# Will this change to a Trainium2 kernel pass its check?

The kernel runs 4 model parts in a row (falcon, t5enc, olmo, t5dec) on the 8 cores of one Trainium2 chip. It is written with Tile and Bass and kept as a source tree under src/, which a build step joins into one file. The check builds it, runs it in the instruction-level simulator with the race detector on, and compares the outputs with a reference. The source before the change passes.

## The change

~~~diff
--- a/src/common/exchange.py
+++ b/src/common/exchange.py
@@ -10,12 +10,10 @@
     ht = k.put(spot, [P, CORES, count * BLOCK], BF)
     gather(k, ht, hown, [(lo * BLOCK, min(lo + step, count) * BLOCK) for lo in range(0, count, step)])
     return ht
+LANES = 3
 def scatter_rows(k, dst, src):
-    with k.tc.collective(replica_groups=GROUP, shared_outs=[dst], sems=1, stream=k.channel) as cc:
+    k.lanes[0] += 1
+    with k.tc.collective(replica_groups=GROUP, shared_outs=[dst], sems=1, stream=(k.channel, k.lanes[0] % LANES)) as cc:
         inc = cc.remote_dma_broadcast_einops(dst, src, remote_sem=cc.sems[0], rearrange="R (S t) f -> S (R t) f", sizes={"t": SHARE})
         cc.wait_inc(cc.sems[0], inc, acquire=[dst])
-def gather_rows(k, dram, src):
-    with k.tc.collective(replica_groups=GROUP, shared_outs=[dram], sems=1, stream=k.channel) as cc:
-        inc = cc.remote_dma_broadcast_einops(dram, src, remote_sem=cc.sems[0], repeat="R p f -> S (R p) f")
-        cc.wait_inc(cc.sems[0], inc, acquire=[dram])
 
--- /dev/null
+++ b/src/common/first.py
@@ -0,0 +1,33 @@
+from concourse import mybir
+from concourse.libnrt import ArmIdentity
+from concourse.replica_groups import get_cc_xor_peer_info
+from src.common.dims import CORES, GROUP
+ARMS = 128
+ENGINES = 2
+def route(arm):
+    rank = arm.logical % CORES
+    peer = get_cc_xor_peer_info(arm.logical, rank, node_id_4=arm.node_id_4)
+    return rank, peer, peer.peer_dma_mask
+def engine_masks():
+    common = [0xFFFF] * CORES
+    for i in range(ARMS):
+        rank, _, mask = route(ArmIdentity(i, n=ARMS))
+        common[rank] &= mask
+    masks = []
+    for rank, mask in enumerate(common):
+        bits = [i for i in range(16) if mask >> i & 1]
+        masks.append(sum(1 << bits[(ENGINES * rank + j) % len(bits)] for j in range(ENGINES)))
+    return masks
+def send(k, dram, src):
+    masks = engine_masks()
+    with k.tc.collective(replica_groups=GROUP, shared_outs=[dram[:, :, :]], sems=1, stream="first") as cc:
+        for arm in k.tc.SwitchCoreId([mybir.EngineType.Pool], n=ARMS):
+            rank, peer, _ = route(arm)
+            cc.remote_dma(dram[rank], src, remote_sem=cc.sems[0], pid=peer.peer_pid, routing_id=peer.peer_routing_id, dma_engine_mask=masks[rank])
+            if rank == 0:
+                cc.wait_inc(cc.sems[0], CORES * ENGINES, acquire=[dram[:, :, :]])
+def on_first(k, emit):
+    for arm in k.tc.SwitchCoreId([mybir.EngineType.Pool], n=ARMS):
+        if arm.logical % CORES == 0:
+            emit()
+
--- a/src/common/kernel.py
+++ b/src/common/kernel.py
@@ -5,7 +5,7 @@
     def __init__(self, tc, ins, outs, sbuf, psum):
         self.tc, self.nc, self.ins, self.outs = tc, tc.nc, ins, outs
         self.pe, self.act, self.dve, self.pool, self.sp = tc.nc.tensor, tc.nc.scalar, tc.nc.vector, tc.nc.gpsimd, tc.nc.sync
-        self.arena, self.turns = Arena(sbuf, psum), [0]
+        self.arena, self.turns, self.lanes = Arena(sbuf, psum), [0], [0]
         self.shared = {}
         self.stage, self.banks, self.channel = "start", None, None
         self.consts = self.vectors = self.sends = self.receives = None
--- a/src/common/publish.py
+++ b/src/common/publish.py
@@ -1,11 +1,13 @@
+from src.common import first
 from src.common.chains import idle
 from src.common.dims import BF, CORES, D, P, SHARE
-from src.common.exchange import gather_rows
 def steps(k, y, part, out, name):
     every = k.nc.dram_tensor(name, [CORES, part.size, D], BF)
-    gather_rows(k, every[:, :, :].rearrange("r p f -> (r p) f"), y[part.rows, :])
+    first.send(k, every, y[part.rows, :])
     yield idle(30.0, True)
-    for j, block in enumerate(part.blocks):
-        dst = out[block * P : (block + 1) * P, :].rearrange("(r t) f -> r t f", t=SHARE)
-        k.pool.dma_start(out=dst, in_=every[:, j * SHARE : (j + 1) * SHARE, :])
+    def store():
+        for j, block in enumerate(part.blocks):
+            dst = out[block * P : (block + 1) * P, :].rearrange("(r t) f -> r t f", t=SHARE)
+            k.pool.dma_start(out=dst, in_=every[:, j * SHARE : (j + 1) * SHARE, :])
+    first.on_first(k, store)
 
~~~

## Review

The diff replaces, in scatter_rows, the stream k.channel by a pair of k.channel and a rotating lane, and adds the stream "first" for the output sends. Which lines of src/ set or use channel, call scatter_rows, gather_rows or publish, and open other collectives?

~~~text
$ grep -rnE 'channel|scatter_rows|gather_rows|publish|collective\(|stream=|SwitchCoreId' src
src/common/flip.py:2:def rows_to_channels(k, xn, part, gain=None, bias=None):
src/common/partial.py:3:from src.common.exchange import scatter_rows
src/common/partial.py:20:                    scatter_rows(k, got[:, j, :], piece[:])
src/common/publish.py:3:from src.common.exchange import gather_rows
src/common/publish.py:6:    gather_rows(k, every[:, :, :].rearrange("r p f -> (r p) f"), y[part.rows, :])
src/common/stream.py:50:def by_channel(w):
src/common/consts.py:32:    pool.affine_select(out=tile, in_=tile, pattern=pattern, base=base, channel_multiplier=per_partition, compare_op=op, fill=fill)
src/common/exchange.py:4:    with k.tc.collective(replica_groups=GROUP, shared_outs=[dst[:]], sems=len(pieces), stream=k.channel) as cc:
src/common/exchange.py:13:def scatter_rows(k, dst, src):
src/common/exchange.py:14:    with k.tc.collective(replica_groups=GROUP, shared_outs=[dst], sems=1, stream=k.channel) as cc:
src/common/exchange.py:17:def gather_rows(k, dram, src):
src/common/exchange.py:18:    with k.tc.collective(replica_groups=GROUP, shared_outs=[dram], sems=1, stream=k.channel) as cc:
src/common/renew.py:12:    hown = flip.rows_to_channels(k, xn, part, gain, bias)
src/common/kernel.py:10:        self.stage, self.banks, self.channel = "start", None, None
src/common/kernel.py:13:    def at(self, stage, banks=None, channel=None):
src/common/kernel.py:15:        here.stage, here.banks, here.channel = stage, banks or self.banks, channel or self.channel
src/t5dec/config.py:3:from src.common.stream import by_channel, by_row
src/t5dec/config.py:12:        yield name, by_channel(ins["t5dec_" + name]), "tiles", "stream"
src/t5dec/config.py:16:        yield name, by_channel(w(name)), "tiles", "early"
src/t5dec/config.py:18:    yield "w_cq", by_channel(w("w_cq")), "tiles", "stream"
src/t5dec/config.py:21:        yield name, by_channel(w(name)), "tiles", "stream"
src/t5dec/layer.py:1:from src.common import glu, norms, proj, publish, residual
src/t5dec/layer.py:13:    yield fork(Side(publish.steps(k.at("d_in", HIGH, "publish"), x, OLMO, k.outs[2], "y2"), True))
src/t5dec/layer.py:28:    yield from publish.steps(k, y, DEC, k.outs[3], "y3")
src/olmo/config.py:3:from src.common.stream import by_channel, by_row
src/olmo/config.py:13:        yield name, by_channel(w(name)), "tiles", "early"
src/olmo/config.py:17:            yield f"{name}{lo // 256}", by_channel(w(name))[:, :, lo : lo + 256], "tiles", "stream"
src/olmo/layer.py:1:from src.common import glu, norms, publish, residual
src/olmo/layer.py:16:    yield fork(Side(publish.steps(k.at("o_in", HIGH, "publish"), x, OLMO, k.outs[1], "y1_main"), True))
src/falcon/config.py:3:from src.common.stream import by_channel, by_row
src/falcon/config.py:13:        yield name, by_channel(w(name)), "tiles", "stream"
src/falcon/config.py:15:    yield "w_up", by_channel(w("w_up")), "tiles", "stream"
src/falcon/layer.py:1:from src.common import norms, publish, residual, rows
src/falcon/layer.py:58:    yield fork(Side(publish.steps(k, k.shared["y0"], FALCON_TAIL, k.outs[0], "y0_tail"), True))
src/falcon/alibi.py:12:        k.pool.iota(gap[:, h, :], pattern=[[1, WIDTH]], base=-OFFSET, channel_multiplier=-1, allow_small_or_imprecise_dtypes=True)
src/t5enc/config.py:3:from src.common.stream import by_channel, by_row
src/t5enc/config.py:14:        yield name, by_channel(w(name)), "tiles", "early"
src/t5enc/config.py:16:    yield "w_gate", by_channel(w("w_gate")), "tiles", "rewind"
src/t5enc/config.py:17:    yield "w_up", by_channel(w("w_up")), "tiles", "stream"
src/t5enc/layer.py:1:from src.common import glu, norms, publish, residual
(42 lines in all)
~~~

The grep printed scatter_rows called at src/common/partial.py:20, into got[:, j, :] from piece, and the collective in exchange.py:4 on k.channel. In partial.py, where do got and piece lie, and what is done before and after each send?

~~~text
$ cat -n src/common/partial.py | sed -n '1,45p'
1	from src.common.chains import busy, idle
2	from src.common.dims import BANK, BF, D, F32, P, SHARE
3	from src.common.exchange import scatter_rows
4	from src.common.proj import COLUMN, accumulate
5	FLIGHT = 8.0
6	class PartialRows:
7	    def __init__(self, k, part, lhs, w, k_tiles, take, bias=None):
8	        self.k, self.part, self.lhs, self.w, self.k_tiles, self.take, self.bias = k, part, lhs, w, k_tiles, take, bias
9	        self.arriving = []
10	    def groups(self, pair, banks):
11	        k, (first, count) = self.k, pair
12	        got = k.receives.next([P, count, D], BF)
13	        for j in range(count):
14	            piece = k.sends.next([P, D], BF)
15	            for n in range(D // BANK):
16	                out = banks.next([P, BANK], F32)
17	                accumulate(k, out[:], [(self.lhs(i, first + j), self.w.part(i, n * BANK, (n + 1) * BANK)) for i in range(self.k_tiles)])
18	                k.copy(piece[:, n * BANK : (n + 1) * BANK], out[:])
19	                if n == D // BANK - 1:
20	                    scatter_rows(k, got[:, j, :], piece[:])
21	                    if j == count - 1:
22	                        self.arriving.append((pair, got))
23	                yield busy(self.k_tiles * BANK * COLUMN)
24	    def adds(self, banks):
25	        k, ((first, count), got) = self.k, self.arriving.pop(0)
26	        rows = slice(first * SHARE, (first + count) * SHARE)
27	        for n in range(D // BANK):
28	            cols = slice(n * BANK, (n + 1) * BANK)
29	            out = banks.next([P, BANK], F32)
30	            terms = [(k.consts.sel[:, first + j, rows], got[:, j, cols]) for j in range(count)]
31	            if self.bias is not None:
32	                terms.append(self.bias(n, SHARE * count))
33	            accumulate(k, out[rows, :], terms)
34	            self.take(rows, cols, out)
35	            yield busy(len(terms) * BANK * COLUMN)
36	    def run(self, banks):
37	        for pair in self.part.pairs():
38	            yield from self.groups(pair, banks)
39	            if len(self.arriving) > 1:
40	                yield from self.adds(banks)
41	        yield from self.finish(banks)
42	    def finish(self, banks):
43	        while self.arriving:
44	            yield idle(FLIGHT, True)
45	            for _, us, _ in self.adds(banks):
~~~

The same grep showed collectives with stream= and sems=, in exchange.py. Which lines of lib/concourse give the stream argument its meaning, and limit its number or type?

~~~text
$ grep -rnE stream lib/concourse
(library or docs, not printed)
~~~

partial.py:12-20 showed got from k.receives and piece from k.sends, each piece sent after two or more copies; the second grep pointed to lib/concourse/bass.py:1300-1302, 1456 and 1724-1768. Where does the collective implementation use SETS_IN_TURN or a stream for its barriers?

~~~text
$ grep -rnE 'SETS_IN_TURN|def collective|def remote_dma|_barrier_monotonic|stream: |stream ==|stream is|\(.*, stream\)|isinstance\(stream' lib/concourse
(library or docs, not printed)
~~~

The first grep left open what docs say of named streams. Which pages of docs/ describe the collective, its stream and SwitchCoreId?

~~~text
$ grep -rnE 'named stream|stream=|collective\(|SwitchCoreId|remote_dma' docs
(library or docs, not printed)
~~~

The last two greps pointed to lib/concourse/bass.py:811 and 1300-1303 and to docs/trainium-docs/programming-models/02-tile.md:87. Where are Tile's collective, its remote_dma and its wait_inc, and the rule by which one stream's collectives take barrier sets?

~~~text
$ grep -rnE 'def (collective|remote_dma|wait_inc|SwitchCoreId|_collective[a-z_]*|_barrier[a-z_]*|get_cc_xor_peer_info)\(|SETS_IN_TURN|shared_outs:|issue-order token' lib/concourse
(library or docs, not printed)
~~~

The first grep showed publish.steps used at src/olmo/layer.py:16 with the channel "publish", and src/olmo/layer.py importing publish. Which tiles are y there, and what runs beside that side chain?

~~~text
$ cat -n src/olmo/layer.py | sed -n '1,40p'
1	from src.common import glu, norms, publish, residual
2	from src.common.attention import Attention
3	from src.common.chains import Side, fork, idle, join
4	from src.common.dims import ACT, ALU, BF, D, F32, P
5	from src.common.heads_out import HeadsOut
6	from src.common.parts import OLMO
7	from src.common.plan import HIGH, LOW, narrow
8	from src.common.renew import normed
9	from src.olmo import qkv
10	from src.olmo import config as c
11	from src.olmo.config import Columns
12	ROWS = OLMO.rows
13	def main(k, x, before, late):
14	    k = k.at("o_in", HIGH, "main")
15	    ht = yield from normed(k, x, OLMO, None, c.EPS, None)
16	    yield fork(Side(publish.steps(k.at("o_in", HIGH, "publish"), x, OLMO, k.outs[1], "y1_main"), True))
17	    gain, turns = qkv.parameters(k)
18	    k = k.at("o_qkv", HIGH)
19	    q, keys, v = yield from qkv.steps(k, ht, gain, turns)
20	    yield join(before[0])
21	    k = k.at("o_attn", HIGH)
22	    gains = gain_row(k, "olmo_g_a2")
23	    mixt, x1 = k.put("mixt", [P, 2, c.TOKENS], BF), k.put("xo", [P, D], F32)
24	    out = HeadsOut(k, OLMO, mixt, k.stream.use("olmo.w_o"), residual.keep_in(k, x1), k.ring())
25	    heads = Attention(k, narrow(HIGH), c.HEAD, q, keys, v, lambda qb: qb + 1, lambda h, qb: k.consts.causal[:, (1 - qb) * P :], c.SCALE, out.done)
26	    yield from out.beside(heads.steps(OLMO.blocks))
27	    k = k.at("o_out", HIGH)
28	    yield from out.rest(k.ring())
29	    add_normed(k, x, x1, gains, x1)
30	    xb = k.put("xn", [P, D], BF)
31	    k.dve.tensor_copy(xb[ROWS, :], x1[ROWS, :])
32	    yield idle(9.0)
33	    ht = yield from normed(k, xb, OLMO, None, c.EPS, None)
34	    yield join(before[1])
35	    k = k.at("o_mlp", HIGH)
36	    late(k)
37	    gains = gain_row(k, "olmo_g_m2")
38	    total = k.put("total", [P, D], F32)
39	    weights = (Columns(k.stream, "w_gate"), Columns(k.stream, "w_up"), k.stream.use("olmo.w_down"))
40	    yield from glu.Glu(k, ACT.Silu, c.OWN_HIDDEN // P, ht, OLMO, "hid", residual.keep_in(k, total), weights).steps()
~~~

olmo/layer.py:13-19 showed a forked side chain sending x in channel "publish" beside qkv; the first grep showed y1_main with y0_tail, y2 and y3. The def grep pointed to lib/concourse/tile.py:2266. What does its text say of streams, of issue order and of cores that do not wait?

~~~text
$ cat -n lib/concourse/tile.py | sed -n '2266,2345p'
(library or docs, not printed)
~~~

The same grep pointed to lib/concourse/tile.py:1854, 1873, 1914 and 1978 for keys and tokens. How do a pair stream and a named stream get barrier semaphores and issue-order tokens, and what does that order leave free between two streams?

~~~text
$ cat -n lib/concourse/tile.py | sed -n '1935,2014p'
(library or docs, not printed)
~~~

tile.py:2337-2341 showed that, for given replica groups, every further stream takes on its first use another set of barrier semaphores (two with alternate_barrier_sems, not used here), with an id and a Pool register for each, which are not given back, and 1984-1995 a token for each barrier set where no entry= is given, as here, so nothing there ties two lanes. How many channels does src/ set, and where are the sends and receives rings and the number of collective semaphores made?

~~~text
$ grep -rnE 'receives|sends|\.at\(|collective|PartialRows\(|TileContext|semaphore' src
src/schedule.py:24:    k.sends, k.receives = k.slots("ysend", 4096, 2), k.at("f_attn").slots("yrecv", 8192, 2)
src/schedule.py:26:    own = falcon.inputs(k.at("f_in"))
src/common/heads_out.py:7:        self.rows = PartialRows(k, part, lambda i, slot: mixt[:, i, SLOTS[slot] * P : (SLOTS[slot] + 1) * P], w, 2, take, bias)
src/common/partial.py:12:        got = k.receives.next([P, count, D], BF)
src/common/partial.py:14:            piece = k.sends.next([P, D], BF)
src/common/exchange.py:4:    with k.tc.collective(replica_groups=GROUP, shared_outs=[dst[:]], sems=len(pieces), stream=k.channel) as cc:
src/common/exchange.py:14:    with k.tc.collective(replica_groups=GROUP, shared_outs=[dst], sems=1, stream=k.channel) as cc:
src/common/exchange.py:18:    with k.tc.collective(replica_groups=GROUP, shared_outs=[dram], sems=1, stream=k.channel) as cc:
src/common/glu.py:28:        yield from PartialRows(self.k, self.part, lhs, self.w_down, self.tiles, self.take).run(self.banks)
src/common/kernel.py:11:        self.consts = self.vectors = self.sends = self.receives = None
src/common/kernel.py:12:        self.stream = Stream(self.at("start"), self.sp)
src/t5dec/layer.py:11:    k = k.at("d_in", HIGH, "main")
src/t5dec/layer.py:13:    yield fork(Side(publish.steps(k.at("d_in", HIGH, "publish"), x, OLMO, k.outs[2], "y2"), True))
src/t5dec/layer.py:14:    k = k.at("d_self", HIGH)
src/t5dec/layer.py:21:    k = k.at("d_cross", HIGH)
src/t5dec/layer.py:25:    k = k.at("d_mlp", HIGH)
src/t5dec/memory.py:14:    k = k.at("start", (0, 1, 2, 3))
src/olmo/layer.py:14:    k = k.at("o_in", HIGH, "main")
src/olmo/layer.py:16:    yield fork(Side(publish.steps(k.at("o_in", HIGH, "publish"), x, OLMO, k.outs[1], "y1_main"), True))
src/olmo/layer.py:18:    k = k.at("o_qkv", HIGH)
src/olmo/layer.py:21:    k = k.at("o_attn", HIGH)
src/olmo/layer.py:27:    k = k.at("o_out", HIGH)
src/olmo/layer.py:35:    k = k.at("o_mlp", HIGH)
src/falcon/layer.py:16:    k = k.at("f_in", HIGH, "main")
src/falcon/layer.py:21:    k = k.at("f_qkv", LOW)
src/falcon/layer.py:25:    k = k.at("f_attn", LOW)
src/falcon/layer.py:37:    k = k.at("f_out", LOW)
src/falcon/layer.py:41:    k = k.at("f_mlp", LOW)
src/falcon/layer.py:46:    k = k.at("f_out", HIGH, "tail")
src/falcon/layer.py:53:    k = k.at("f_out", HIGH, "tail")
src/falcon/layer.py:56:    k = k.at("f_mlp", LOW)
src/falcon/mlp.py:19:    yield from PartialRows(k, part, lhs, w_down, TILES, take, bias).run(banks)
src/t5enc/layer.py:13:    k = k.at("e_in", HIGH, "main")
src/t5enc/layer.py:15:    yield fork(Side(publish.steps(k.at("e_in", HIGH, "publish"), x, FALCON_MAIN, k.outs[0], "y0_main"), True))
src/t5enc/layer.py:17:    k = k.at("e_qkv", HIGH)
src/t5enc/layer.py:20:    k = k.at("e_attn", HIGH)
src/t5enc/layer.py:32:    k = k.at("e_out", HIGH)
src/t5enc/layer.py:36:    k = k.at("e_mlp", HIGH)
src/t5enc/layer.py:43:    k = k.at("e_out", LOW, "tail")
src/t5enc/layer.py:50:    k = k.at("e_out", LOW, "tail")
(42 lines in all)
~~~

Still open from the def grep, which pointed to lib/concourse/tile.py:1108: by how much does one remote_dma raise the remote semaphore for its engine mask, which arms may skip the wait, and does the send of an arm hold its source and its destination in the tile order?

~~~text
$ cat -n lib/concourse/tile.py | sed -n '1108,1187p'
(library or docs, not printed)
~~~

tile.py:1156-1157 gave, for the fused form, one increment per engine of the mask, and 1121-1122, for a send without local_sem, a local completion that releases the source; skipped waits stay unshown. schedule.py:24 makes the ysend and yrecv rings with argument 2. The olmo file imports src/common/plan.py: where does the plan place these rings, y and x, and who shares the bytes?

~~~text
$ cat -n src/common/plan.py | sed -n '1,80p'
1	KB = 1024
2	STAGES = (
3	    "start f_in f_qkv f_attn f_out f_mlp e_in e_qkv e_attn e_out e_mlp "
4	    "o_in o_qkv o_attn o_out o_mlp d_in d_self d_cross d_mlp"
5	).split()
6	CONST, ROWS, CROSS, HT, QKV, WORK, Y, STREAM, TOP = (n * KB for n in (0, 6, 26, 34, 66, 82, 123, 147, 207))
7	def _all(offset, size):
8	    return [(offset, size, "start", "d_mlp")]
9	def _at(*places):
10	    return [(offset, int(size * KB), *when.split()) for offset, size, when in places]
11	def _attn(offset, size):
12	    return _at(*((offset, size, when) for when in ("f_attn f_out", "e_attn e_out", "o_attn o_attn", "d_self d_cross")))
13	def _heads(offset, small):
14	    return _at((offset, 4, "f_qkv f_out"), (offset, 4, "e_qkv e_out"), (small, 1, "o_qkv o_attn"), (small, 1, "d_self d_cross"))
15	SPOTS = {
16	    "ident": _all(CONST, 256),
17	    "sel": _all(CONST + 256, 2048),
18	    "pick": _all(CONST + 2304, 256),
19	    "causal": _all(CONST + 2560, 512),
20	    "eps": _all(CONST + 3072, 32),
21	    "vecs": _all(CONST + 3104, 992),
22	    "stat": _all(CONST + 4096, 2048),
23	    "x": _all(ROWS, 8 * KB),
24	    "xn": _all(ROWS + 8 * KB, 4 * KB),
25	    "hown": _all(ROWS + 12 * KB, 4 * KB),
26	    "yrow": _all(ROWS + 16 * KB, 4 * KB),
27	    "kc": _all(CROSS, 4 * KB),
28	    "vc": _all(CROSS + 4 * KB, 4 * KB),
29	    "ht": _at((HT, 32, "start f_attn"), (HT, 24, "f_out e_qkv"), (HT, 8, "e_out d_mlp")),
30	    "ht2": _at((HT + 24 * KB, 8, "f_out e_in"), (HT + 8 * KB, 16, "e_out o_out")),
31	    "natural": _at((HT + 24 * KB, 8, "o_in d_self")),
32	    "qt": _heads(QKV, QKV + 9 * KB),
33	    "kt": _heads(QKV + 4 * KB, QKV + 10 * KB),
34	    "v": _heads(QKV + 8 * KB, QKV + 11 * KB),
35	    "vt": _at((QKV + 12 * KB, 4, "f_qkv f_qkv"), (QKV + 12 * KB, 4, "e_qkv e_qkv")),
36	    "hid": _at((QKV, 12, "f_mlp f_mlp"), (QKV, 4, "e_mlp e_mlp"), (QKV, 4, "o_mlp o_mlp"), (QKV, 4, "d_mlp d_mlp")),
37	    "hid2": _at((QKV + 12 * KB, 4, "f_mlp e_in"), (QKV + 4 * KB, 5, "e_mlp o_out")),
38	    "memt": _at((WORK, 16, "start f_qkv")),
39	    "memt2": _at((Y, 16, "start f_qkv")),
40	    "mrow": _at((QKV, 16, "start f_in")),
41	    "s": _attn(WORK, 8),
42	    "p": _attn(WORK + 8 * KB, 4),
43	    "pt": _attn(WORK + 12 * KB, 4),
44	    "mix": _attn(WORK + 16 * KB, 1),
45	    "mixt": _at(*((WORK + 20 * KB, 4, when) for when in ("f_attn f_out", "e_attn e_out", "o_attn o_out", "d_self d_cross"))),
46	    "band": _at((WORK + 24 * KB, 16, "start f_out"), (WORK + 24 * KB, 12, "e_qkv e_out")),
47	    "rope": _at((WORK + 24 * KB, 8, "o_in o_qkv")),
48	    "turned": _at((WORK + 32 * KB, 4, "o_qkv o_qkv")),
49	    "spin": _at((QKV + 12 * KB, 4, "o_qkv o_qkv")),
50	    "junk": _at((QKV, 1, "o_qkv o_qkv")),
51	    "total": _at((HT + 8 * KB, 8, "o_mlp o_mlp")),
52	    "gains": _at((WORK + 24 * KB, 4, "o_attn o_mlp")),
53	    "xo": _at((WORK + 28 * KB, 8, "o_attn o_mlp")),
54	    "brow": _at((WORK + 40 * KB, 1, "start e_in")),
55	    "gate": _at(*((WORK + 36 * KB, 4, when) for when in ("e_mlp o_out", "o_mlp d_mlp"))),
56	    "ysend": _at((Y + 16 * KB, 8, "start d_mlp")),
57	    "yrecv": _at((Y, 16, "f_attn d_mlp")),
58	    "stream": _all(STREAM, TOP - STREAM),
59	    "early": _at((WORK, 24, "f_mlp e_qkv"), (WORK, 24, "e_mlp o_qkv"), (WORK, 24, "o_mlp d_in")),
60	    "late": _at((WORK + 24 * KB, 8, "f_mlp e_in")),
61	}
62	def check():
63	    at = {s: i for i, s in enumerate(STAGES)}
64	    live = [(name, o, o + n, at[a], at[b]) for name, spots in SPOTS.items() for o, n, a, b in spots]
65	    for i, (name, lo, hi, a, b) in enumerate(live):
66	        assert lo % 32 == 0 and hi <= TOP and a <= b, name
67	        for other, lo2, hi2, a2, b2 in live[:i]:
68	            assert hi <= lo2 or hi2 <= lo or b < a2 or b2 < a, f"{name} and {other} share bytes"
69	LOW, HIGH = (0, 1, 2, 3), (4, 5, 6, 7)
70	class AttentionBanks:
71	    def __init__(self, scores, probs, mix, proj):
72	        self.scores, self.probs, self.mix, self.proj = scores, probs, mix, proj
73	WIDE = AttentionBanks((0, 2), (4, 5), 6, (7,))
74	def narrow(half):
75	    return AttentionBanks(half[:1], half[2:3], half[3], half)
~~~

plan.py:56-57 and schedule.py:24 answered the placement of the rings: ysend is two slots of 4 KB and yrecv two of 8 KB, and check() at 62-68 refuses shared bytes between names in one stage; who writes yrow was not shown. Left open are the skipped waits on cores other than the first of the group, and the exact supply of Pool registers. Does the changed kernel pass the check?

## Verdict

1. The change spreads the scatter collectives over three lanes per channel, and sends published rows to rank 0 alone, which waits and stores them.
2. Before, scatters in a channel shared one stream and thus one issue-order token (tile.py:1984-1995). Now lanes have separate tokens and barrier sets. Each collective still names its own got[:, j, :] in shared_outs, takes its own entry barrier and acquires that destination, so order between lanes is likely not needed for the data.
3. Ring memory: plan.py:56-57 gives ysend 8 KB for two slots of 4096 bytes and yrecv 16 KB for two of 8192 (schedule.py:24); the assertion at plan.py:62-68 keeps other names off those bytes in those stages. Slot release is Tile's, and partial.py:36-40 drains the oldest pair once the scatters of two have been issued, and finish drains the rest.
4. Count: tile.py:1156-1157 gives one increment per engine for the fused form; the plain form is likely the same. Eight senders with two engines give CORES * ENGINES = 16. Whether every intersected mask keeps two bits was not read.
5. Source: tile.py:1121-1122 releases it by a local completion.
6. The risk that weighs most is the skipped wait on other ranks: a later user of the semaphore slot could signal rank 0 early. The next entry barrier needs rank 0's own signal, which likely follows its wait. Open, weighed as safe.
7. Barrier semaphores and Pool registers grow with the lanes (tile.py:2339-2341); their limit was not read. Open, likely within it.

Forecast: passes.

## The check

~~~text
tile_stack_falcon_t5_olmo_t5dec_b.py: 41 modules, 1292 lines
Relative error of output 0 in the simulator: 4.733e-03
Relative error of output 1 in the simulator: 6.153e-03
Relative error of output 2 in the simulator: 6.964e-03
Relative error of output 3 in the simulator: 8.034e-03
1 passed
~~~

## What the pass rests on

The check passed with the count CORES * ENGINES in send; the def grep pointed to wait_inc at lib/concourse/tile.py:727. What does its text say of the count, of acquire, and of arms that do not call it?

~~~text
$ cat -n lib/concourse/tile.py | sed -n '727,800p'
(library or docs, not printed)
~~~

tile.py:756-760 says that arms may announce different totals and that the join pads the smaller ones; with neither entry= nor alternate_barrier_sems given, as here, the ready signal of the next collective on the slot or with the token waits for the count. Is it the total in send that keeps the stores behind the last sender's rows?

The total CORES * ENGINES in send of first.py makes the reads of dram on the first core of the group wait for 16 increments, two for each of eight senders. With one sender's increments left out, 14 of the 16 satisfy the wait, so the stores in publish.py may read rows that one core has yet to deliver, and the semaphore has increments that no wait covers. The race detector should find the read of dram unordered with a remote write, or the increments unordered with the wait.

~~~diff
--- a/src/common/first.py
+++ b/src/common/first.py
@@ -25,7 +25,7 @@
             rank, peer, _ = route(arm)
             cc.remote_dma(dram[rank], src, remote_sem=cc.sems[0], pid=peer.peer_pid, routing_id=peer.peer_routing_id, dma_engine_mask=masks[rank])
             if rank == 0:
-                cc.wait_inc(cc.sems[0], CORES * ENGINES, acquire=[dram[:, :, :]])
+                cc.wait_inc(cc.sems[0], (CORES - 1) * ENGINES, acquire=[dram[:, :, :]])
 def on_first(k, emit):
     for arm in k.tc.SwitchCoreId([mybir.EngineType.Pool], n=ARMS):
         if arm.logical % CORES == 0:
~~~

The build should succeed and the run should fail in the race detector, most likely with a SemaphoreRace on the collective semaphore of the stream "first" on worker 1, otherwise with a RaceCondition on a y tensor in DRAM.

~~~text
tile_stack_falcon_t5_olmo_t5dec_b.py: 41 modules, 1292 lines
E   concourse.bass_interp.WorkerRaceCondition: Worker process crashed during simulation: 1 (exit code 1)
E   Worker 1 raised bass_rust.SemaphoreRace: core 4 (I-3062) increments semaphore 103:collective_2_88 from 62 to 64 and is ordered neither after Pool (I-16278)'s wait for it >= 62 nor after core 0 (I-3064) (incremented it to 50), core 5 (I-3063) (incremented it to 52), core 2 (I-3067) (incremented it to 54), core 1 (I-3066) (incremented it to 56), core 3 (I-3068) (incremented it to 58), core 6 (I-3060) (incremented it to 60), core 7 (I-3061) (incremented it to 62), which that wait counted: on hardware it may land first and be what that wait saw instead.
1 failed
~~~

## Why

In src/common/first.py, send has each of the eight cores send its rows to rank 0 over two engines, and rank 0 announces CORES * ENGINES, 16, with acquire on dram, ahead of the stores in publish.py. With (CORES - 1) * ENGINES as the only edit the run failed: the SemaphoreRace names collective_2_88, a wait for at least 62, seven cores' increments of two up to 62, and core 4's unordered increment from 62 to 64. That bears out the total; the runs do not isolate the three lanes in exchange.py, the ysend and yrecv slots, or the waits skipped on other ranks. In these runs a wait that left out one sender's two increments failed, while 16 in send held, as did the waits in exchange.py, before and after the change, that announce the inc returned by their broadcast.

Read before the verdict: src/common/partial.py:1-45, src/olmo/layer.py:1-40, lib/concourse/tile.py:2266-2345, lib/concourse/tile.py:1935-2014, lib/concourse/tile.py:1108-1187, src/common/plan.py:1-80.
